# Will this change to a Trainium2 kernel pass its check?

The kernel runs 3 model parts in a row (unet, mamba780, pythia1b) on the 8 cores of one Trainium2 chip. It is written with Tile and Bass and kept as a source tree under src/, which a build step joins into one file. The check builds it, runs it in the instruction-level simulator with the race detector on, and compares the outputs with a reference. The source before the change passes.

## The change

~~~diff
--- a/src/mamba/rows.py
+++ b/src/mamba/rows.py
@@ -19,8 +19,8 @@
         freed.append(s.act.up(A.copy(out=part[:, 2 * n : 2 * n + 2, i, :], in_=bank[:, 0:384].rearrange("p (s c) -> p s c", c=GROUP))))
         s.act.owns(bank)
         s.pe.owns(bank)
-    s.pe.owns(yg, wo)
-    s.act.owns(part)
+    s.pe.done(yg, wo)
+    s.act.done(part)
 def finish(k, pid):
     nc, a = k.nc, k.arena
     V, tot, total, y1s = nc.vector, a["ma.tot"], a["ma.sum"], a["ma.y1s"]
--- a/src/pythia/load.py
+++ b/src/pythia/load.py
@@ -13,16 +13,16 @@
 def cache(k, ins):
     v = k.arena["py.v"]
     k.stream.load("py.v", [(v, v[:, :, :], ins["pythia1b_v_past"][:, 0, :, :].rearrange("b s e -> s b e"))])
-def attention(k, ins):
+def attention(k, ins, names):
     a = k.arena
     tiles = lambda n: ins["pythia1b_" + n][:, :].rearrange("(t p) n -> p t n", p=128)
-    k.stream.load("py.w", [(a[f"py.{n}"], a[f"py.{n}"][:, :, :], tiles(m)) for n, m in (("wq", "w_q"), ("wk", "w_k"), ("wv", "w_v"), ("wo", "w_o"))])
+    for n in names:
+        w = a["py." + n.replace("_", "")]
+        k.stream.load("py." + n, [(w, w[:, :, :], tiles(n))])
 def up(k, ins):
     w = k.arena["py.wup"]
     k.stream.load("py.wup", [(w, w[:, :, :], ins["pythia1b_w_up"][:, :].rearrange("(t p) n -> p t n", p=128))])
-def down(k, ins):
-    rows = ins["pythia1b_w_down"][:, :].rearrange("(t p) n -> p t n", p=128)
-    for i, part in enumerate((slice(0, EARLY), slice(EARLY, UP))):
-        w = k.arena[f"py.wdown{i}"]
-        k.stream.load("py.wdown", [(w, w[:, :, :], rows[:, part, :])])
+def down(k, ins, part):
+    w, rows = k.arena[f"py.wdown{part}"], ins["pythia1b_w_down"][:, :].rearrange("(t p) n -> p t n", p=128)
+    k.stream.load("py.wdown", [(w, w[:, :, :], rows[:, slice(EARLY, UP) if part else slice(0, EARLY), :])])
 
--- a/src/schedule.py
+++ b/src/schedule.py
@@ -45,6 +45,7 @@
     pythia_load.keys(k, ins)
     unet_load.output(k, ins)
     mamba_load.steps(k, ins)
+    pythia_load.cache(k, ins)
     unet_setup.columns(k)
     unet_setup.spread(k, 6, 3, 4)
     mamba_setup.vectors(k, 6)
@@ -55,25 +56,27 @@
     gate(a["un.H0b1"])
     mamba_load.inputs(k, ins)
     mamba_load.outputs(k, ins)
+    pythia_load.attention(k, ins, ("w_v", "w_o"))
     unet.attention(k)
     warm(k, "warm4", 12)
     unet.finish(k)
     pythia_setup.turn_keys(k, 0, 6)
     warm(k, "warm5", 16)
     gate(a["y0.3"])
-    pythia_load.attention(k, ins)
-    pythia_load.cache(k, ins)
+    pythia_load.attention(k, ins, ("w_q", "w_k"))
     pythia_load.up(k, ins)
     mamba.enter(k)
     unet.store(k, outs)
     mamba.body(k)
-    pythia_load.down(k, ins)
+    pythia_load.down(k, ins, 0)
     mamba.share(k)
+    gate(a["ma.pays"])
+    pythia_load.down(k, ins, 1)
     mamba.reduce(k)
     pythia.enter(k, lambda s, part: busy(k, s, (3, 8)[part]))
     pythia.project(k)
+    pythia.attention(k)
     mamba.rows_out(k)
-    pythia.attention(k)
     tc.no_sync_barrier()
     pythia.outputs(k)
     warm(k, "warm6", 18)
--- a/src/unet/attend.py
+++ b/src/unet/attend.py
@@ -1,22 +1,29 @@
 from concourse import mybir
 from src.common.tables import EXP, preload
+from src.unet import qkv
 ALU = mybir.AluOpType
 ACT = mybir.ActivationFunctionType
-UNITS = ((0, 0), (1, 0), (0, 1), (1, 1), (2, 0), (2, 1), (0, 2), (1, 2), (0, 3), (1, 3))
+UNITS = ((0, 0), (1, 0), (0, 1), (1, 1), (0, 2), (1, 2), (2, 0), (2, 1), (0, 3), (1, 3))
 SCORE, TURN, OUT, MIX = (0, 1, 2), (3, 4), (5, 6), 7
 N = len(UNITS)
-def run(k):
+def run(k, H):
     nc, a = k.nc, k.arena
     T, A, V, bank, ident = nc.tensor, nc.scalar, nc.vector, a.bank, a["ident"]
     kT, qT, kq3, q3, v = (a["un." + n] for n in ("kT", "qT", "kq3", "q3", "v"))
     p, pT, mix, total, nmax = (a["un." + n] for n in ("p", "pT", "mix", "sum", "nmax"))
     with k.sections.open("un.attend") as s:
         preload(k, EXP)
+        ready = qkv.run(k, s, H)
+        s.act.hold(T, ready["qT"])
+        s.dve.hold(T, ready["kT"])
         scored, highest, raised, turned, copied, mixed, scaled = ([0] * N for _ in range(7))
         def score(u):
             h, i = UNITS[u]
             if u >= 3:
                 s.act.hold(T, raised[u - 3])
+            if h == 2:
+                s.aux.hold(T)
+                s.act.hold(T, ready["third"])
             q, key = (q3[:, 128 * i : 128 * i + 128], kq3[0:64, :]) if h == 2 else (qT[64 * h : 64 * h + 64, 128 * i : 128 * i + 128], kT[64 * h : 64 * h + 64, :])
             scored[u] = s.pe.up(T.matmul(bank[SCORE[u % 3]][:, :], lhsT=q, rhs=key, start=True, stop=True))
         def soften(u):
@@ -28,6 +35,9 @@
             raised[u] = s.act.up(A.activation(out=p[:, u % 3, :], in_=bank[SCORE[u % 3]][:, :], func=ACT.Exp, bias=nmax[:, u : u + 1], scale=1.0, accum_out=total[:, u : u + 1]))
         def turn(u):
             s.act.hold(T, raised[u])
+            if u == 0:
+                s.dve.hold(T, ready["v"])
+                s.act.hold(T, ready["third"])
             if u >= 2:
                 s.act.hold(T, copied[u - 2])
             half = a.half(TURN[u % 2])
@@ -61,7 +71,7 @@
             s.dve.up(V.tensor_copy(out=out[:, :], in_=half[0:n, 0 : 128 * len(tiles)]))
             s.dve.done(out)
         pair, third = slice(0, 128), slice(128, 192)
-        after = {3: (a["un.mixsa"], pair, (0, 1)), 5: (a["un.mixs3"], third, (0, 1)), 7: (a["un.mixsb"], pair, (2,)), 9: (a["un.mixsc"], pair, (3,))}
+        after = {3: (a["un.mixsa"], pair, (0, 1)), 5: (a["un.mixsb"], pair, (2,)), 7: (a["un.mixs3"], third, (0, 1)), 9: (a["un.mixsc"], pair, (3,))}
         for u in (0, 1):
             score(u)
             soften(u)
@@ -76,5 +86,8 @@
                 if u - 1 in after:
                     send(*after[u - 1])
         s.pe.owns(kT, qT, kq3, q3, v, ident)
-        s.all_own(p, pT, mix, total, nmax, *bank)
+        s.act.owns(qT, kq3)
+        s.dve.owns(kT, v)
+        for c in (s.pe, s.act, s.dve):
+            c.owns(p, pT, mix, total, nmax, *bank)
 
--- a/src/unet/layer.py
+++ b/src/unet/layer.py
@@ -1,6 +1,5 @@
-import concourse.bass as bass
 from src.common.exchange import gather
-from src.unet import attend, conv, norm, out, qkv
+from src.unet import attend, conv, norm, out
 CHANNELS = "R (p a) c -> S (R p) a c"
 def spread(k, n, m):
     a = k.arena
@@ -20,12 +19,10 @@
     spread(k, 0, 0)
 def attention(k):
     a, tc = k.arena, k.tc
-    qkv.run(k, both(k, 0))
-    k.nc.scalar.dma_start(out=a["un.q3"][:, :], in_=a["un.kq3"][64:128, bass.ds(k.apid % 2 * 256, 256)])
-    attend.run(k)
+    attend.run(k, both(k, 0))
     third, slots = a["un.mixall3"][:, :, :].rearrange("p g (h n) -> p (g h) n", h=2), "R p n -> S p R n"
     pair = lambda t: (a[f"un.mixall{t}"][:, :, :], a[f"un.mixs{t}"][:, :], slots, None)
-    gather(tc, pair("a"), (third, a["un.mixs3"][:, :], slots, None), pair("b"), pair("c"))
+    gather(tc, pair("a"), pair("b"), (third, a["un.mixs3"][:, :], slots, None), pair("c"))
 def finish(k):
     a = k.arena
     out.run(k)
--- a/src/unet/qkv.py
+++ b/src/unet/qkv.py
@@ -1,44 +1,47 @@
+import concourse.bass as bass
 from concourse import mybir
 from src.unet.config import EOF_SCALE, ROW
 ALU = mybir.AluOpType
 ACT = mybir.ActivationFunctionType
-def run(k, H):
+def run(k, s, H):
     nc, a = k.nc, k.arena
-    T, bank = nc.tensor, a.bank
-    kT, qT, kq3, v, col = a["un.kT"], a["un.qT"], a["un.kq3"], a["un.v"], a["un.colf"]
-    with k.sections.open("un.qkv") as s:
-        made = [0] * 7
-        for side in (0, 1):
-            for b, w in enumerate((a["un.w3"], a["un.wk"], a["un.wq"])):
-                out = bank[b][:, 256 * side : 256 * side + 256]
-                for t in range(ROW):
-                    ins = T.matmul(out, lhsT=w[:, t, :], rhs=H[side][t % 2][:, t // 2, 1:257], start=t == 0, stop=t == ROW - 1)
-                if side:
-                    made[b] = s.pe.up(ins)
-                    s.pe.owns(w)
-            for i in (2 * side, 2 * side + 1):
-                acc = bank[3 + i][:, 0:192]
-                for t in range(ROW):
-                    at = 1 + 128 * (i % 2)
-                    ins = T.matmul(acc, lhsT=H[side][t % 2][:, t // 2, at : at + 128], rhs=a["un.wv"][:, t, :], start=t == 0, stop=t == ROW - 1)
-                made[3 + i] = s.pe.up(ins)
-        A, V = nc.scalar, nc.vector
-        def values(i):
-            s.pe.hold(V, made[3 + i])
-            s.dve.up(V.tensor_tensor(out=v[:, i, :], in0=bank[3 + i][:, 0:192], in1=a["un.bvb"][:, :], op=ALU.add))
-        values(0)
-        values(1)
-        s.pe.hold(A, made[0])
-        s.act.up(A.activation(out=kq3[64:128, :], in_=bank[0][64:128, :], func=ACT.Identity, bias=col[64:128, 2:3], scale=EOF_SCALE))
-        s.act.up(A.activation(out=kq3[0:64, :], in_=bank[0][0:64, :], func=ACT.Identity, bias=col[0:64, 2:3], scale=1.0))
-        s.act.done(kq3)
-        s.pe.hold(A, made[1])
-        s.act.up(A.activation(out=kT[:, :], in_=bank[1][:, :], func=ACT.Identity, bias=col[:, 0:1], scale=1.0))
-        s.pe.hold(A, made[2])
-        s.act.up(A.activation(out=qT[:, :], in_=bank[2][:, :], func=ACT.Identity, bias=col[:, 1:2], scale=EOF_SCALE))
-        values(2)
-        values(3)
-        s.pe.owns(*H[0], *H[1], a["un.wv"], *bank[0:7])
-        s.act.owns(kT, qT, col, *bank[0:3])
-        s.dve.owns(v, a["un.bvb"], *bank[3:7])
+    T, bank, A, V = nc.tensor, a.bank, nc.scalar, nc.vector
+    kT, qT, kq3, q3, v, col = a["un.kT"], a["un.qT"], a["un.kq3"], a["un.q3"], a["un.v"], a["un.colf"]
+    made = [0] * 7
+    KQ3, KT, QT, VAL = bank[7], bank[0], bank[1], bank[2:6]
+    for side in (0, 1):
+        for b, (acc, w) in enumerate(((KQ3, a["un.w3"]), (KT, a["un.wk"]), (QT, a["un.wq"]))):
+            out = acc[:, 256 * side : 256 * side + 256]
+            for t in range(ROW):
+                ins = T.matmul(out, lhsT=w[:, t, :], rhs=H[side][t % 2][:, t // 2, 1:257], start=t == 0, stop=t == ROW - 1)
+            if side:
+                made[b] = s.pe.up(ins)
+                s.pe.owns(w)
+        for i in (2 * side, 2 * side + 1):
+            acc = VAL[i][:, 0:192]
+            for t in range(ROW):
+                at = 1 + 128 * (i % 2)
+                ins = T.matmul(acc, lhsT=H[side][t % 2][:, t // 2, at : at + 128], rhs=a["un.wv"][:, t, :], start=t == 0, stop=t == ROW - 1)
+            made[3 + i] = s.pe.up(ins)
+    def values(i):
+        s.pe.hold(V, made[3 + i])
+        return s.dve.up(V.tensor_tensor(out=v[:, i, :], in0=VAL[i][:, 0:192], in1=a["un.bvb"][:, :], op=ALU.add))
+    values(0)
+    values(1)
+    s.pe.hold(A, made[0])
+    s.act.up(A.activation(out=kq3[64:128, :], in_=KQ3[64:128, :], func=ACT.Identity, bias=col[64:128, 2:3], scale=EOF_SCALE))
+    s.act.chain(A)
+    s.aux.up(A.dma_start(out=q3[:, :], in_=kq3[64:128, bass.ds(k.apid % 2 * 256, 256)]), 16)
+    s.pe.hold(V, made[1])
+    keyed = s.dve.up(V.tensor_scalar(out=kT[:, :], in0=KT[:, :], scalar1=col[:, 0:1], scalar2=None, op0=ALU.add))
+    s.pe.hold(A, made[2])
+    n = s.act.up(A.activation(out=qT[:, :], in_=QT[:, :], func=ACT.Identity, bias=col[:, 1:2], scale=EOF_SCALE))
+    third = s.act.up(A.activation(out=kq3[0:64, :], in_=KQ3[0:64, :], func=ACT.Identity, bias=col[0:64, 2:3], scale=1.0))
+    values(2)
+    m = values(3)
+    s.pe.owns(*H[0], *H[1], a["un.wv"])
+    s.act.owns(col)
+    s.aux.owns(kq3, q3)
+    s.dve.owns(a["un.bvb"], col)
+    return {"qT": n, "kT": keyed, "v": m, "third": third}
 
~~~

## Review

The change moves loads, rewrites unet qkv and attend into one section, and turns owns into done in mamba rows. Which files make up src/, so that the section, arena and stream helpers can be found?

~~~text
$ wc -l src/*
    1 src/NAME
  206 src/build.py
   43 src/common/arena.py
    9 src/common/columns.py
   61 src/common/consts.py
   14 src/common/exchange.py
   13 src/common/kit.py
   17 src/common/norm.py
   46 src/common/order.py
   28 src/common/stream.py
    4 src/common/tables.py
    9 src/common/warm.py
   15 src/main.py
   12 src/mamba/config.py
   72 src/mamba/decay.py
   26 src/mamba/layer.py
   29 src/mamba/load.py
   41 src/mamba/mix.py
   27 src/mamba/plan.py
   65 src/mamba/prep.py
   93 src/mamba/project.py
   33 src/mamba/rows.py
   30 src/mamba/setup.py
   56 src/mamba/tail.py
   62 src/pythia/attend.py
    9 src/pythia/config.py
   27 src/pythia/finish.py
   16 src/pythia/layer.py
   27 src/pythia/load.py
   41 src/pythia/mlp.py
   56 src/pythia/norm.py
   32 src/pythia/plan.py
   38 src/pythia/qkv.py
   48 src/pythia/setup.py
   81 src/schedule.py
   79 src/unet/attend.py
   10 src/unet/config.py
   42 src/unet/conv.py
   35 src/unet/layer.py
   48 src/unet/load.py
   67 src/unet/norm.py
   21 src/unet/out.py
   34 src/unet/plan.py
   43 src/unet/qkv.py
   34 src/unet/setup.py
 1800 total
~~~

The listing shows 45 files, with src/common/order.py at 46 lines as the likely home of the section helper. How do hold, up, owns, done, chain, all_own and the aux counter work there?

~~~text
$ cat -n src/common/order.py | sed -n '1,46p'
1	from contextlib import contextmanager
2	SETS = 6
3	LINES = ("pe", "act", "dve", "pool", "aux")
4	def views(tensors):
5	    return [t[:] for t in {t.name: t for t in tensors}.values()]
6	class Count:
7	    def __init__(self, tc, name):
8	        self.sem, self.n, self.tensors, self.early = tc.alloc_semaphore(name), 0, [], {}
9	    def up(self, ins, by=1):
10	        ins.then_inc(self.sem, by)
11	        self.n += by
12	        return self.n
13	    def hold(self, engine, n=None):
14	        n = self.n if n is None else n
15	        if n > 0:
16	            engine.wait_ge(self.sem, n)
17	    def owns(self, *tensors):
18	        self.tensors += tensors
19	    def done(self, *tensors):
20	        self.early.setdefault(self.n, []).extend(tensors)
21	    def chain(self, engine):
22	        self.hold(engine)
23	class Section:
24	    def __init__(self, counts):
25	        for c in counts:
26	            c.n, c.tensors, c.early = 0, [], {}
27	        self.pe, self.act, self.dve, self.pool, self.aux = counts
28	        self.rows, self.values, self.sums = [], [], []
29	    def all_own(self, *tensors):
30	        for c in (self.pe, self.act, self.dve, self.pool, self.aux):
31	            if c.n:
32	                c.owns(*tensors)
33	class Sections:
34	    def __init__(self, tc):
35	        self.tc, self.turn = tc, 0
36	        self.sets = [[Count(tc, f"{line}{i}") for line in LINES] for i in range(SETS)]
37	    @contextmanager
38	    def open(self, name):
39	        counts = self.sets[self.turn % SETS]
40	        self.turn += 1
41	        done, s = {}, Section(counts)
42	        with self.tc.tile_critical(name=name, done=done):
43	            yield s
44	            for c in counts:
45	                for n, tensors in sorted({**c.early, **({c.n: c.early.get(c.n, []) + c.tensors} if c.n else {})}.items()):
46	                    done[(c.sem, n)] = views(tensors)
~~~

The listing shows src/common/stream.py at 28 lines, which the changed loads call. Which queue and semaphore does load use, and what makes it wait?

~~~text
$ cat -n src/common/stream.py | sed -n '1,28p'
1	from src.common.order import views
2	RING = 8
3	class Stream:
4	    def __init__(self, tc):
5	        self.tc, self.nc, self.turn, self.gate = tc, tc.nc, 0, None
6	        self.ring = [tc.alloc_semaphore(f"load{i}") for i in range(RING)]
7	    def after(self, tensor):
8	        self.gate = tensor
9	    def _begin(self):
10	        if self.gate is not None:
11	            self.nc.sync.keepalive_nop([self.nc.sync.lower_ap(self.gate[:])])
12	        self.gate = None
13	        return self.nc.sync
14	    def load(self, name, rows):
15	        for tensor, view, src in rows:
16	            sem = self.ring[self.turn % RING]
17	            self.turn += 1
18	            done = {(sem, 16): [tensor[:]] + ([self.gate[:]] if self.gate is not None else [])}
19	            with self.tc.tile_critical(name=f"{name}{self.turn}", done=done):
20	                self._begin().dma_start(out=view, in_=src).then_inc(sem, 16)
21	    def group(self, name, rows, queue=None):
22	        sem = self.ring[self.turn % RING]
23	        self.turn += 1
24	        tensors = [r[0] for r in rows] + ([self.gate] if queue is None and self.gate is not None else [])
25	        with self.tc.tile_critical(name=name, done={(sem, 16 * len(rows)): views(tensors)}):
26	            q = queue or self._begin()
27	            for _, view, src in rows:
28	                q.dma_start(out=view, in_=src).then_inc(sem, 16)
~~~

The listing shows src/unet/attend.py at 79 lines, whose section the change merges with qkv. Which instruction waits on which count there, in full, before the change?

~~~text
$ cat -n src/unet/attend.py | sed -n '1,79p'
1	from concourse import mybir
2	from src.common.tables import EXP, preload
3	ALU = mybir.AluOpType
4	ACT = mybir.ActivationFunctionType
5	UNITS = ((0, 0), (1, 0), (0, 1), (1, 1), (2, 0), (2, 1), (0, 2), (1, 2), (0, 3), (1, 3))
6	SCORE, TURN, OUT, MIX = (0, 1, 2), (3, 4), (5, 6), 7
7	N = len(UNITS)
8	def run(k):
9	    nc, a = k.nc, k.arena
10	    T, A, V, bank, ident = nc.tensor, nc.scalar, nc.vector, a.bank, a["ident"]
11	    kT, qT, kq3, q3, v = (a["un." + n] for n in ("kT", "qT", "kq3", "q3", "v"))
12	    p, pT, mix, total, nmax = (a["un." + n] for n in ("p", "pT", "mix", "sum", "nmax"))
13	    with k.sections.open("un.attend") as s:
14	        preload(k, EXP)
15	        scored, highest, raised, turned, copied, mixed, scaled = ([0] * N for _ in range(7))
16	        def score(u):
17	            h, i = UNITS[u]
18	            if u >= 3:
19	                s.act.hold(T, raised[u - 3])
20	            q, key = (q3[:, 128 * i : 128 * i + 128], kq3[0:64, :]) if h == 2 else (qT[64 * h : 64 * h + 64, 128 * i : 128 * i + 128], kT[64 * h : 64 * h + 64, :])
21	            scored[u] = s.pe.up(T.matmul(bank[SCORE[u % 3]][:, :], lhsT=q, rhs=key, start=True, stop=True))
22	        def soften(u):
23	            s.pe.hold(V, scored[u])
24	            highest[u] = s.dve.up(V.tensor_reduce(out=nmax[:, u : u + 1], in_=bank[SCORE[u % 3]][:, :], axis=mybir.AxisListType.X, op=ALU.max, negate=True))
25	            s.dve.hold(A, highest[u])
26	            if u >= 3:
27	                s.pe.hold(A, turned[u - 3])
28	            raised[u] = s.act.up(A.activation(out=p[:, u % 3, :], in_=bank[SCORE[u % 3]][:, :], func=ACT.Exp, bias=nmax[:, u : u + 1], scale=1.0, accum_out=total[:, u : u + 1]))
29	        def turn(u):
30	            s.act.hold(T, raised[u])
31	            if u >= 2:
32	                s.act.hold(T, copied[u - 2])
33	            half = a.half(TURN[u % 2])
34	            for r in range(4):
35	                ins = T.transpose(out=half[:, 128 * r : 128 * r + 128], in_=p[:, u % 3, 128 * r : 128 * r + 128], identity=ident[:, :])
36	            turned[u] = s.pe.up(ins)
37	            s.pe.hold(A, turned[u])
38	            if u >= 3:
39	                s.pe.hold(A, mixed[u - 3])
40	            copied[u] = s.act.up(A.copy(out=pT[:, u % 3, :], in_=half[:, 0:512]))
41	        def weigh(u):
42	            h, i = UNITS[u]
43	            s.act.hold(T, copied[u])
44	            if u >= 2:
45	                s.dve.hold(T, scaled[u - 2])
46	            out = bank[OUT[u % 2]][:, 0:64]
47	            for r in range(4):
48	                ins = T.matmul(out, lhsT=pT[:, u % 3, 128 * r : 128 * r + 128], rhs=v[:, r, 64 * h : 64 * h + 64], start=r == 0, stop=r == 3)
49	            mixed[u] = s.pe.up(ins)
50	            s.act.hold(V, raised[u])
51	            s.dve.up(V.reciprocal(out=total[:, u : u + 1], in_=total[:, u : u + 1]))
52	            s.dve.chain(V)
53	            s.pe.hold(V, mixed[u])
54	            scaled[u] = s.dve.up(V.tensor_scalar(out=mix[:, i, 64 * h : 64 * h + 64], in0=out, scalar1=total[:, u : u + 1], scalar2=None, op0=ALU.mult))
55	        def send(out, cols, tiles):
56	            s.dve.hold(T)
57	            half, n = a.half(MIX), out.shape[0]
58	            for at, i in enumerate(tiles):
59	                ins = T.transpose(out=half[0:n, 128 * at : 128 * at + 128], in_=mix[:, i, cols], identity=ident[:, :])
60	            s.pe.hold(V, s.pe.up(ins))
61	            s.dve.up(V.tensor_copy(out=out[:, :], in_=half[0:n, 0 : 128 * len(tiles)]))
62	            s.dve.done(out)
63	        pair, third = slice(0, 128), slice(128, 192)
64	        after = {3: (a["un.mixsa"], pair, (0, 1)), 5: (a["un.mixs3"], third, (0, 1)), 7: (a["un.mixsb"], pair, (2,)), 9: (a["un.mixsc"], pair, (3,))}
65	        for u in (0, 1):
66	            score(u)
67	            soften(u)
68	        for u in range(N + 1):
69	            if u + 2 < N:
70	                score(u + 2)
71	                soften(u + 2)
72	            if u < N:
73	                turn(u)
74	            if u:
75	                weigh(u - 1)
76	                if u - 1 in after:
77	                    send(*after[u - 1])
78	        s.pe.owns(kT, qT, kq3, q3, v, ident)
79	        s.all_own(p, pT, mix, total, nmax, *bank)
~~~

The listing shows src/mamba/rows.py at 33 lines, where the change swaps owns for done on yg, wo and part. Which counts and freed values guard these tensors, and what comes before line 22?

~~~text
$ cat -n src/mamba/rows.py | sed -n '1,33p'
1	import concourse.bass as bass
2	from concourse import mybir
3	from src.mamba.config import GROUP, VAL
4	ALU = mybir.AluOpType
5	BANKS = (1, 2, 5, 6)
6	RING = len(BANKS)
7	def partial(k, s, first, last):
8	    nc, a = k.nc, k.arena
9	    T, A, yg, wo, part = nc.tensor, nc.scalar, a["ma.yg"], a["ma.wo"], a["ma.part"]
10	    freed = s.rows
11	    for n in range(first, last):
12	        at, (i, n) = len(freed), divmod(n, 4)
13	        bank = a.bank[BANKS[at % RING]]
14	        if at >= RING:
15	            s.act.hold(T, freed[at - RING])
16	        for m in range(VAL):
17	            ins = T.matmul(bank[:, 0:384], lhsT=yg[:, m, 128 * i : 128 * i + 128], rhs=wo[:, m, 384 * n : 384 * n + 384], start=m == 0, stop=m == VAL - 1)
18	        s.pe.hold(A, s.pe.up(ins))
19	        freed.append(s.act.up(A.copy(out=part[:, 2 * n : 2 * n + 2, i, :], in_=bank[:, 0:384].rearrange("p (s c) -> p s c", c=GROUP))))
20	        s.act.owns(bank)
21	        s.pe.owns(bank)
22	    s.pe.owns(yg, wo)
23	    s.act.owns(part)
24	def finish(k, pid):
25	    nc, a = k.nc, k.arena
26	    V, tot, total, y1s = nc.vector, a["ma.tot"], a["ma.sum"], a["ma.y1s"]
27	    with k.sections.open("ma.y1") as s:
28	        for i in range(3):
29	            y0 = a[f"y0.{i}"]
30	            s.dve.up(V.scalar_tensor_tensor(
31	                out=y1s[:, i, :], in0=total[:, i, :], scalar=tot[:, 24 + i : 25 + i], in1=y0[:, bass.ds(pid * GROUP, GROUP)], op0=ALU.mult, op1=ALU.add))
32	            s.dve.owns(y0)
33	        s.dve.owns(tot, total, y1s)
~~~

The listing shows src/pythia/plan.py at 32 lines, which places the weights whose loads move earlier. At which zone offsets do py.v, py.wq, py.wk, py.wv, py.wo, py.wup and py.wdown lie?

~~~text
$ cat -n src/pythia/plan.py | sed -n '1,32p'
1	from src.common.arena import BF16, F32
2	from src.pythia.config import B, EARLY, HEAD, IN, PART, PAST, UP
3	VECTORS = (("g_a", IN), ("b_a", IN), ("g_m", IN), ("b_m", IN), ("b_o", IN), ("b_down", IN), ("b_up", UP), ("b_q", PART), ("b_k", PART), ("b_v", PART))
4	ROWS = sum(n for _, n in VECTORS)
5	def at(name):
6	    first = 0
7	    for n, rows in VECTORS:
8	        if n == name:
9	            return first, first + rows
10	        first += rows
11	def weights(a):
12	    a.pack("w3", 0, *((f"py.{n}", [128, IN, HEAD], BF16) for n in ("wq", "wk", "wv")), ("py.wo", [128, PART, 2048], BF16))
13	    a.pack("kv", 0, ("py.keys", [128, PART, B, PAST], BF16), ("py.v", [128, B, HEAD], BF16))
14	    a.pack("w3", 0, ("py.raw", [128, B, HEAD], BF16))
15	    a.pack("u", 0, ("py.wup", [128, IN, 1024], BF16))
16	    a.pack("w1", 0, ("py.wdown0", [128, EARLY, 2048], BF16), ("py.wdown1", [128, UP - EARLY, 2048], BF16))
17	    a.pack(
18	        "vec", 3200,
19	        ("py.rows", [ROWS, 128], BF16), ("py.col", [128, ROWS], F32), ("py.turn", [128, 2], BF16), ("py.bq", [128, PART], F32),
20	    )
21	def place(a):
22	    small = [128, PART, B]
23	    a.pack(
24	        "u", 59456,
25	        ("py.x2", [128, 12, B], BF16), ("py.mean", [128, B], F32), ("py.var", [128, B], F32), ("py.c", [128, IN, B], F32), ("py.cm", [128, IN, B], F32),
26	        ("py.ha", [128, IN, B], BF16), ("py.hm", [128, IN, B], BF16), ("py.q", small, BF16), ("py.k", small, BF16), ("py.vn", small, F32), ("py.kq", small, F32),
27	        ("py.sT", [128, B], F32), ("py.nm", [B, 1], F32), ("py.tot", [B, 1], F32), ("py.e", [B, PAST + 1], F32), ("py.p", [B, PAST + 1], BF16),
28	        ("py.pT", [128, B], BF16), ("py.dg", [B, B], BF16), ("py.t", small, F32), ("py.mix", small, BF16), ("py.pre", [128, UP, B], F32), ("py.hid", [128, UP, B], BF16),
29	        ("py.xb", [128, IN, B], F32), ("py.part", [128, IN, B], BF16), ("py.y", [128, IN, B], BF16),
30	    )
31	    a.pack("w2", 0, ("py.all", [128, 8, IN * B], BF16))
32	    a.pack("kv", 0, ("py.rowsout", [B, 2048], BF16))
~~~

The listing shows src/mamba/plan.py at 27 lines, which places tensors that may share zones with the moved loads. At which zone offsets do ma.pays, the mamba weights and the mamba working tensors lie?

~~~text
$ cat -n src/mamba/plan.py | sed -n '1,27p'
1	from src.common.arena import BF16, F32
2	from src.mamba.config import IN, MINE, POS, VAL
3	ROWS = 35
4	G_A, G_O, TAP = 0, 12, 15
5	def tap(m, j):
6	    return TAP + 3 * j + m if m < VAL else TAP + 12 + 2 * j + m - VAL
7	def weights(a):
8	    a.pack("w1", 0, ("ma.wu", [128, IN, MINE + 256], BF16), ("ma.wz", [128, IN, MINE], BF16), ("ma.h", [128, IN, POS], BF16))
9	    a.pack("w2", 0, ("ma.wdt", [128, IN, 6], BF16), ("ma.wo", [128, VAL, 1536], BF16))
10	    a.pack(
11	        "vec", 2560,
12	        ("ma.rows", [ROWS, 128], BF16), ("ma.col", [128, ROWS], F32), ("ma.head", [1, 18], BF16), ("ma.per", [128, 18], F32), ("ma.skip", [128, 3], F32), ("ma.na", [128, 6], F32),
13	    )
14	def place(a):
15	    at = a.pack("u", 32768, ("ma.junk", [128, 1280], BF16), ("ma.dg", [128, 3, 128], F32), ("ma.R", [128, POS], F32), ("ma.x", [128, 2, POS], F32))
16	    at = a.pack("u", at, ("ma.acc", [128, VAL + 2, POS], F32))
17	    at = a.pack("u", at, ("ma.uc", [128, VAL + 2, POS], BF16), ("ma.sg", [128, VAL, POS], BF16), ("ma.vd", [128, 3, MINE], BF16), ("ma.link", [128, 768], BF16))
18	    at = a.pack("u", at, ("ma.fade", [128, 6, 768], BF16), ("ma.y", [128, VAL, POS], BF16), ("ma.y2", [128, VAL, POS], BF16), ("ma.yg", [128, VAL, POS], BF16))
19	    a.pack(
20	        "u", at,
21	        ("ma.R3", [96, POS], BF16), ("ma.run", [6, POS], F32), ("ma.lo", [6, POS], BF16), ("ma.dtb", [128, 6], F32),
22	        ("ma.ss", [128, 3, 3], F32), ("ma.rs", [128, 3], F32), ("ma.dt", [128, 3, 6], F32), ("ma.dta", [128, 3, 6], F32), ("ma.d3", [128, 3, 18], BF16), ("ma.nrun", [128, 3, 6], F32),
23	        ("ma.res", [128, 12, 24], BF16), ("ma.mid", [128, 12, 24], F32), ("ma.tot", [128, 27], F32), ("xp", [128, 16, 24], BF16),
24	    )
25	    at = a.pack("u", 32768, ("ma.part", [128, 8, 3, 192], BF16), ("ma.sum", [128, 3, 192], BF16), ("ma.y1s", [128, 3, 192], BF16))
26	    at = a.pack("u", at, ("ma.pay", [128, 342], BF16), ("ma.pays", [128, 8, 342], BF16))
27	    a.pack("u", 32768 + 2560 + 1536 + 1536 + 3072 + 7680, ("ma.y1", [128, 3, 1536], BF16))
~~~

The mamba rows lines show owns at the final count and a ring of four banks with waits on act. Open hazards: done binds yg, wo and part to the current count; where is partial called, and do later increments or accesses in that section touch them?

~~~text
$ cat -n src/mamba/tail.py | sed -n '1,56p'
1	from concourse import mybir
2	from src.common.arena import F32
3	from src.common.norm import rsqrt_act
4	from src.common.tables import LOGS, preload
5	from src.mamba.config import INNER, POS, TAIL, VAL
6	ALU = mybir.AluOpType
7	PART, SUM = 3, 4
8	N = 12 * TAIL
9	SQ = TAIL + 3
10	def squares(pay):
11	    return pay.bitcast(F32)[..., N // 2 : N // 2 + SQ]
12	def partial(k):
13	    nc, a = k.nc, k.arena
14	    T, V, y2, yg, wo, ones, pay = nc.tensor, nc.vector, a["ma.y2"], a["ma.yg"], a["ma.wo"], a["ones"], a["ma.pay"]
15	    bank, last = a.bank[PART], slice(POS - TAIL, POS)
16	    with k.sections.open("ma.partial") as s:
17	        for m in range(VAL):
18	            T.matmul(bank[:, N : N + TAIL], lhsT=ones[:, :], rhs=y2[:, m, last], start=m == 0, stop=m == VAL - 1)
19	        for i in range(3):
20	            for m in range(VAL):
21	                T.matmul(bank[:, N + TAIL + i : N + TAIL + i + 1], lhsT=y2[:, m, 128 * i : 128 * i + 128], rhs=ones[:, 0:1], start=m == 0, stop=m == VAL - 1)
22	        for n in range(12):
23	            for m in range(VAL):
24	                ins = T.matmul(bank[:, TAIL * n : TAIL * n + TAIL], lhsT=wo[:, m, 128 * n : 128 * n + 128], rhs=yg[:, m, last], start=m == 0, stop=m == VAL - 1)
25	        s.pe.hold(V, s.pe.up(ins))
26	        s.dve.up(V.tensor_copy(out=pay[:, 0:N], in_=bank[:, 0:N]))
27	        s.dve.up(V.tensor_copy(out=squares(pay[:, :]), in_=bank[:, N : N + SQ]))
28	        s.pe.owns(y2, yg, wo, ones)
29	        s.dve.owns(pay)
30	        s.all_own(bank)
31	def finish(k, fill):
32	    nc, a = k.nc, k.arena
33	    T, V, pays, tot, xp, res = nc.tensor, nc.vector, a["ma.pays"], a["ma.tot"], a["xp"], a["ma.res"]
34	    bank = a.bank[SUM]
35	    with k.sections.open("ma.finish") as s:
36	        fill(s)
37	        preload(k, LOGS)
38	        for r in range(8):
39	            ins = T.matmul(bank[:, 0:N], lhsT=a["ident"][:, :], rhs=pays[:, r, 0:N], start=r == 0, stop=r == 7)
40	        s.pe.up(ins)
41	        s.dve.up(V.tensor_reduce(out=tot[:, :], in_=squares(pays[:, :, :]).rearrange("p r c -> p c r"), axis=mybir.AxisListType.X, op=ALU.add))
42	        s.dve.hold(nc.scalar)
43	        rsqrt_act(k, s, tot[:, :], tot[:, :], 1.0 / INNER)
44	        s.act.hold(V)
45	        s.pe.hold(V)
46	        sums = bank[:, 0:N].rearrange("p (n t) -> p n t", t=TAIL)
47	        scale = tot[:, 0:TAIL].unsqueeze(1).to_broadcast([128, 12, TAIL])
48	        mid = a["ma.mid"]
49	        s.dve.up(V.tensor_tensor(out=mid[:, :, :], in0=sums, in1=scale, op=ALU.mult))
50	        s.dve.chain(V)
51	        s.dve.up(V.tensor_tensor(out=xp[:, 0:12, :], in0=mid[:, :, :], in1=res[:, :, :], op=ALU.add))
52	        s.dve.chain(V)
53	        s.dve.up(V.tensor_copy(out=xp[:, 12:16, :], in_=xp[:, 0:4, :]))
54	        s.pe.owns(a["ident"])
55	        s.dve.owns(xp, mid, res)
56	        s.all_own(pays, tot, bank)
~~~

Open hazards: rows_out now follows pythia.attention. What do share, reduce and rows_out read, write and send in src/mamba/layer.py?

~~~text
$ cat -n src/mamba/layer.py | sed -n '1,26p'
1	from concourse import mybir
2	from src.common.exchange import gather, reduce_columns
3	from src.mamba import prep, project, rows, setup, tail
4	ROWS = "rows"
5	def enter(k):
6	    prep.run(k)
7	    setup.blank(k)
8	def body(k):
9	    project.run(k)
10	def share(k):
11	    a = k.arena
12	    tail.partial(k)
13	    words = mybir.dt.int32
14	    gather(k.tc, (a["ma.pays"][:, :, :].bitcast(words), a["ma.pay"][:, :].bitcast(words), "R p n -> S p R n", None))
15	    prep.wrap(k)
16	    tail.finish(k, lambda s: rows.partial(k, s, 0, 12))
17	def reduce(k):
18	    a = k.arena
19	    part, total = a["ma.part"][:, :, :, :].rearrange("p s i c -> p (s i c)"), a["ma.sum"][:, :, :].rearrange("p i c -> p (i c)")
20	    reduce_columns(k.tc, (total, part, "R p (S x) -> S p x"), stream=ROWS)
21	def rows_out(k):
22	    a = k.arena
23	    rows.finish(k, k.vpid)
24	    gather(k.tc, (a["ma.y1"][:, :, :], a["ma.y1s"][:, :, :], "R p i c -> S p i (R c)", None), stream=ROWS)
25	def store(k, outs):
26	    k.nc.sync.dma_start(out=outs[1][:, :].rearrange("(i p) c -> p i c", p=128), in_=k.arena["ma.y1"][:, :, :])
~~~

The layer and rows lines show ma.finish filling with rows.partial, so pe 12 and act 12 follow the last rows access. The new query copy runs in the section with k.apid on the scalar queue. Where are apid, pid and the preload helper defined, and where else is the aux counter used?

~~~text
$ grep -rnE 'apid|pid\b|\.aux|def preload|stream=|dummy|manual_schedule' src
src/mamba/layer.py:20:    reduce_columns(k.tc, (total, part, "R p (S x) -> S p x"), stream=ROWS)
src/mamba/layer.py:23:    rows.finish(k, k.vpid)
src/mamba/layer.py:24:    gather(k.tc, (a["ma.y1"][:, :, :], a["ma.y1s"][:, :, :], "R p i c -> S p i (R c)", None), stream=ROWS)
src/mamba/rows.py:24:def finish(k, pid):
src/mamba/rows.py:31:                out=y1s[:, i, :], in0=total[:, i, :], scalar=tot[:, 24 + i : 25 + i], in1=y0[:, bass.ds(pid * GROUP, GROUP)], op0=ALU.mult, op1=ALU.add))
src/mamba/load.py:12:        todo.append((rows, rows[TAP + 3 * j : TAP + 3 * j + 3, :], cut(line[bass.ds(k.pid * MINE, MINE)])))
src/mamba/load.py:25:    st.group("ma.wu", [(u, u[:, :, MINE:], w[:, :, 3072:3328]), (u, u[:, :, 0:MINE], w[:, :, bass.ds(k.pid * MINE, MINE)])])
src/common/kit.py:12:        self.pid, self.apid, self.vpid = nc.sync.partition_id(), nc.scalar.partition_id(), nc.vector.partition_id()
src/common/tables.py:3:def preload(k, name):
src/common/order.py:27:        self.pe, self.act, self.dve, self.pool, self.aux = counts
src/common/order.py:30:        for c in (self.pe, self.act, self.dve, self.pool, self.aux):
src/common/exchange.py:4:def gather(tc, *parts, stream=None):
src/common/exchange.py:5:    with tc.collective(replica_groups=GROUPS, shared_outs=[p[0] for p in parts], sems=len(parts), stream=stream) as cc:
src/common/exchange.py:10:def reduce_columns(tc, *parts, stream=None):
src/common/exchange.py:11:    with tc.collective(replica_groups=GROUPS, shared_outs=[p[0] for p in parts], shared_ins=[p[1] for p in parts], sems=len(parts), stream=stream) as cc:
src/unet/layer.py:24:    k.nc.scalar.dma_start(out=a["un.q3"][:, :], in_=a["un.kq3"][64:128, bass.ds(k.apid % 2 * 256, 256)])
src/unet/load.py:19:def heads(pid):
src/unet/load.py:20:    return bass.ds(pid * 128, 128), bass.ds(pid // 2 * 64 + 1024, 64)
src/unet/load.py:23:    two, third = heads(k.pid)
src/unet/load.py:35:    two, third = heads(k.pid)
src/unet/load.py:42:    two, third = heads(k.pid)
~~~

The grep showed aux used nowhere in the old source outside order.py, so the new query copy alone adds its 16. Pythia's plan puts py.raw and py.wq at w3 offset 0, so early loads of py.wv and py.wo could overwrite raw keys. What values have B, HEAD, IN, PART, PAST, EARLY, UP, ROW, SIDE, TAPS and EOF_SCALE, and which packs lie in the zones w1, w2, w3 and kv?

~~~text
$ grep -rnE '^(B|IN|EARLY|HEAD|PART|PAST|UP|ROW|SIDE|TAPS|POS|HALF|EOF_SCALE|SCALE|TILES)\b.*=|pack\("(w1|w2|w3|kv|const|keep)"' src
src/mamba/config.py:1:POS, CH, INNER = 384, 1536, 3072
src/mamba/config.py:2:TILES = POS // 128
src/mamba/config.py:3:IN = CH // 128
src/mamba/config.py:8:TAPS = 4
src/mamba/tail.py:7:PART, SUM = 3, 4
src/mamba/plan.py:8:    a.pack("w1", 0, ("ma.wu", [128, IN, MINE + 256], BF16), ("ma.wz", [128, IN, MINE], BF16), ("ma.h", [128, IN, POS], BF16))
src/mamba/plan.py:9:    a.pack("w2", 0, ("ma.wdt", [128, IN, 6], BF16), ("ma.wo", [128, VAL, 1536], BF16))
src/pythia/config.py:1:B, CH, PAST = 24, 2048, 128
src/pythia/config.py:2:IN = CH // 128
src/pythia/config.py:3:HEAD = 256
src/pythia/config.py:4:PART = HEAD // 128
src/pythia/config.py:5:UP = 1024 // 128
src/pythia/config.py:7:SCALE = 0.0625
src/pythia/config.py:9:EARLY = 3
src/pythia/plan.py:12:    a.pack("w3", 0, *((f"py.{n}", [128, IN, HEAD], BF16) for n in ("wq", "wk", "wv")), ("py.wo", [128, PART, 2048], BF16))
src/pythia/plan.py:13:    a.pack("kv", 0, ("py.keys", [128, PART, B, PAST], BF16), ("py.v", [128, B, HEAD], BF16))
src/pythia/plan.py:14:    a.pack("w3", 0, ("py.raw", [128, B, HEAD], BF16))
src/pythia/plan.py:16:    a.pack("w1", 0, ("py.wdown0", [128, EARLY, 2048], BF16), ("py.wdown1", [128, UP - EARLY, 2048], BF16))
src/pythia/plan.py:31:    a.pack("w2", 0, ("py.all", [128, 8, IN * B], BF16))
src/pythia/plan.py:32:    a.pack("kv", 0, ("py.rowsout", [B, 2048], BF16))
src/common/kit.py:13:        self.arena.pack("const", 0, *consts.PLACES)
src/unet/config.py:1:POS, CH, TILES = 512, 1280, 4
src/unet/config.py:3:ROW = 10
src/unet/config.py:4:TAPS = 3
src/unet/config.py:6:SIDE = POS // 2 + 2
src/unet/config.py:7:HALF = MINE // 2
src/unet/config.py:8:HEAD = 64
src/unet/config.py:10:EOF_SCALE = 0.125
src/unet/plan.py:34:    a.pack("keep", 0, *((f"y0.{i}", [128, 1536], BF16) for i in range(4)))
~~~

The config lines give B 24, IN 16, HEAD 256, so py.raw ends at 12288 in w3 while py.wv starts at 16384. The y1 bytes 49152 to 58368 and tot at 80608 lie outside py's 59456 to 71040, so rows_out after attention shares no bytes in the printed packs. Does the changed kernel pass the check?

## Verdict

1. The change merges unet qkv into un.attend, moves loads, releases yg, wo and part early, and puts rows_out behind pythia.attention.
2. The section edge used to order qkv before attend. Now, before score(0), run holds act for qT (bank 1) and dve for kT (bank 0). The dve count also covers values(0) on bank 2. turn(0) holds v and third before banks 3, 4, 5 and 7 are reused.
3. Tile ordered the q3 copy. Now act.chain precedes it, and score with h == 2 holds aux 16 and third. The aux grep shows no other incrementer. kq3 and q3 are listed under aux.
4. send for mixsb follows units 4 and 5, and mixs3 follows 6 and 7, so both read finished mix columns.
5. In w3 py.raw ends at 24*256*2 = 12288, and py.wv starts at 2*16*256*2 = 16384. py.v starts at 12288 in kv, where py.keys ends.
6. rows.partial fills ma.finish first. After pe 12 and act 12, tail.py lines 37 to 56 name none of the three tensors.
7. The py tensors that place() packs into u start at 59456, above ma.y1, ma.sum and ma.y1s, and py.wup ends at 16*1024*2 = 32768, below them; ma.tot lies at 80608, above them. The swap overwrites nothing.
8. The ma.pays gate follows share and waits for earlier work, so no cycle was found. This weighs most, with the shifted semaphore turns; the collective's internals and build.py's join were not read, so a small risk stays open. Likely outcome: it passes.

Forecast: passes.

## The check

~~~text
tile_stack_unet_mamba780_pythia1b.py: 43 modules, 1654 lines
Relative error of output 0 in the simulator: 3.511e-03
Relative error of output 1 in the simulator: 5.360e-03
Relative error of output 2 in the simulator: 5.964e-03
1 passed
~~~

## What the pass rests on

The changed kernel passed with relative errors 3.511e-03, 5.360e-03 and 5.964e-03, but that does not show which wait matters. The query copy into q3 signals aux by 16, and score holds aux for head 2. Does the check fail when that hold is removed?

Before the change Tile ordered the copy of kq3[64:128] into q3 against its readers. In the merged section src/unet/qkv.py adds 16 to aux when the copy ends, and s.aux.hold(T) in score makes the tensor engine wait for that before it reads q3 in units 6 and 7. The hold on third follows an activation behind the start of the copy, not its end. Without the aux hold nothing orders the write of q3 before the matmul, so the race detector likely reports a data race.

~~~diff
--- a/src/unet/attend.py
+++ b/src/unet/attend.py
@@ -22,7 +22,6 @@
             if u >= 3:
                 s.act.hold(T, raised[u - 3])
             if h == 2:
-                s.aux.hold(T)
                 s.act.hold(T, ready["third"])
             q, key = (q3[:, 128 * i : 128 * i + 128], kq3[0:64, :]) if h == 2 else (qT[64 * h : 64 * h + 64, 128 * i : 128 * i + 128], kT[64 * h : 64 * h + 64, :])
             scored[u] = s.pe.up(T.matmul(bank[SCORE[u % 3]][:, :], lhsT=q, rhs=key, start=True, stop=True))
~~~

Data race: the run likely ends with RaceCondition between the DMA write of un.q3 on the scalar queue and the tensor engine matmul of unit 6 that reads un.q3.

~~~text
tile_stack_unet_mamba780_pythia1b.py: 43 modules, 1653 lines
E   concourse.bass_interp.WorkerRaceCondition: Worker process crashed during simulation: 1 (exit code 1), 2 (exit code 1), 3 (exit code 1), 4 (exit code 1), 5 (exit code 1), 6 (exit code 1), 7 (exit code 1), 8 (exit code 1)
E   Worker 1 raised bass_rust.RaceCondition: Single-core race (core 0)
E   READ(timed_kernel/un_q3_179) without proper synchronization with prior op WRITE(timed_kernel/un_q3_179) that updates aux5 to 16, but this READ only waited on aux5 >= 0. The prior op is SDMA packets on HWDGE queue of Activation (qActDynamicHW) engines 0,1,2,3,4,5,6,7,8,9,10,11,12,13,14,15 (#14 on engine 0).
E   Prior Instruction I-1183 : ACT DMACopy out=[dt.bfloat16@timed_kernel/un_q3_179_set:[[256, 64], [1, 256]]] in=[dt.bfloat16@timed_kernel/un_kq3_178_set:R[Activation_tmp_4485][[512, 64], [1, 256]]] queue=qActDynamicHW mode=Copy oob_is_err=True cce_op=AluOpType.bypass single_packet=False ant_dge_precooked=False  update:S[aux5]+=16 layer=timed_kernel
E   Current Instruction I-1297 :  PE Matmult wait:S[act5]>=4 out=[dt.float32@bank0_set:[[512, 128], [1, 512]]] in=[dt.bfloat16@timed_kernel/un_kq3_178_set:[[512, 64], [1, 512]], dt.bfloat16@timed_kernel/un_q3_179_set:[[256, 64], [1, 128]]] start_tensor_calc=True stop_tensor_calc=True tile_size=(64, 128) tile_position=(0, 0)  update:S[pe5]++1 layer=timed_kernel
E   Prior WRITE AP: PhysicalAccessPattern(ap=[[256, 64], [1, 256]], offset=0, dtype=dt.bfloat16, dynamic_ap_info=None, memref='timed_kernel/un_q3_179', memsetref='timed_kernel/un_q3_179_set', shape_register=None, bass_ap=None)
E   Current READ AP: PhysicalAccessPattern(ap=[[256, 64], [1, 128]], offset=0, dtype=dt.bfloat16, dynamic_ap_info=None, memref='timed_kernel/un_q3_179', memsetref='timed_kernel/un_q3_179_set', shape_register=None, bass_ap=None)
E   Shadow view of prior WRITE:668
E   Shadow view of current READ:754
E   Prior Instruction Traceback:
E     File "test_sim_stack_unet_mamba780_pythia1b.py", line 1161, in test_tile_stack_unet_mamba780_pythia1b
E       _rtest()
E     File "test_sim_stack_unet_mamba780_pythia1b.py", line 867, in test_tile_stack_unet_mamba780_pythia1b
E       _ret = tile_stack_unet_mamba780_pythia1b_kernel(tc, ins, outs)
E     File "src/main.py:15, in tile_stack_unet_mamba780_pythia1b_kernel
E       schedule__run(tc, ins, outs)
E     File "src/schedule.py:60, in schedule__run
E       unet_layer__attention(k)
E     File "src/unet/layer.py:22, in unet_layer__attention
E       unet_attend__run(k, unet_layer__both(k, 0))
E     File "src/unet/attend.py:16, in unet_attend__run
E       ready = unet_qkv__run(k, s, H)
E     File "src/unet/qkv.py:34, in unet_qkv__run
E       s.aux.up(A.dma_start(out=q3[:, :], in_=kq3[64:128, unet_qkv__bass.ds(k.apid % 2 * 256, 256)]), 16)
E   Current Instruction Traceback:
E     File "test_sim_stack_unet_mamba780_pythia1b.py", line 1161, in test_tile_stack_unet_mamba780_pythia1b
E       _rtest()
E     File "test_sim_stack_unet_mamba780_pythia1b.py", line 867, in test_tile_stack_unet_mamba780_pythia1b
E       _ret = tile_stack_unet_mamba780_pythia1b_kernel(tc, ins, outs)
E     File "src/main.py:15, in tile_stack_unet_mamba780_pythia1b_kernel
E       schedule__run(tc, ins, outs)
E     File "src/schedule.py:60, in schedule__run
E       unet_layer__attention(k)
E     File "src/unet/layer.py:22, in unet_layer__attention
E       unet_attend__run(k, unet_layer__both(k, 0))
E     File "src/unet/attend.py:79, in unet_attend__run
E       score(u + 2)
E     File "src/unet/attend.py:27, in score
E       scored[u] = s.pe.up(T.matmul(bank[unet_attend__SCORE[u % 3]][:, :], lhsT=q, rhs=key, start=True, stop=True))
E   caused by RuntimeError: in instruction I-1297: OpDebugInfo(OpDebugInfoData { op_name: None, tensorizer_id: None, filename: Some("tile_stack_unet_mamba780_pythia1b.py"), lineno: Some(1203), bass_funcname: Some("unet_attend__run.<locals>.score"), kernel_name: Some("test_tile_stack_unet_mamba780_pythia1b:timed_kernel"), 
E   (The other workers' errors are in this exception's `raised`, and on stderr.)
1 failed
~~~

## Why

In the changed kernel, src/unet/qkv.py starts the copy of part of un.kq3 into un.q3 on the scalar queue, and the copy adds 16 to aux. In src/unet/attend.py, score holds the tensor engine on aux before a head-2 matmul reads un.q3. With that hold removed, the run stopped with RaceCondition: the read of un.q3 had waited only on aux5 >= 0, while the copy's write brings aux5 to 16. This isolates one wait; the bank holds, moved loads, early release in src/mamba/rows.py and later rows_out passed together and were not tested singly.

Here the kernel passed with the un.q3 copy between the qkv and attend sections, and with copy and matmul in one section plus the aux hold; with only the aux hold gone, and the hold on third still in place, un.q3 raced.

Read before the verdict: src/common/order.py:1-46, src/common/stream.py:1-28, src/unet/attend.py:1-79, src/mamba/rows.py:1-33, src/pythia/plan.py:1-32, src/mamba/plan.py:1-27, src/mamba/tail.py:1-56, src/mamba/layer.py:1-26.
